# Will this change to a Trainium2 kernel pass its check?

The kernel runs 3 model parts in a row (bertb, ebf, cerebras) on the 8 cores of one Trainium2 chip. It is written with Tile and Bass and kept as a source tree under src/, which a build step joins into one file. The check builds it, runs it in the instruction-level simulator with the race detector on, and compares the outputs with a reference. The source before the change passes.

## The change

~~~diff
--- a/src/bertb/load.py
+++ b/src/bertb/load.py
@@ -8,9 +8,10 @@
     for key in ("b_q", "b_k", "b_v"):
         heads += [(key, i(key)[0:128], 128), (key + " c", i(key)[128:192], 64)]
     plain = [(key, i(key)[:], 128) for key in ("b_o", "g_a", "b_a", "b_up", "b_down", "g_m", "b_m")]
-    vec = Vectors(w, "b", w.arena.ring(7), heads + plain)
+    return Vectors(w, "b", heads + plain)
+def turn_vectors(w, vec):
+    vec.turn(w.arena.ring(7))
     vec.scaled("b_q scaled", "b_q", 2, SCALE)
-    return vec
 def start(w):
     x = w.ins["bertb_x"]
     raw = w.arena.tile("b.xn", [128, TOKENS // 128, 128 * BLOCKS])
--- a/src/cerebras/attention.py
+++ b/src/cerebras/attention.py
@@ -12,8 +12,8 @@
         lambda h, t: queries[:, h, :],
         lambda h: keys[:, h, :],
         lambda h, kt: values[:, kt, 128 * h:128 * (h + 1)],
+        lambda h, t: mask[:],
         done,
-        lambda h, t: mask[:],
     )
     return mix_t
 
--- a/src/cerebras/load.py
+++ b/src/cerebras/load.py
@@ -7,7 +7,7 @@
 def vectors(w):
     i = lambda key: w.ins["cerebras_" + key]
     keys = ("b_q", "b_k", "b_v", "g_a", "b_a", "b_o", "g_m", "b_m", "b_up", "b_down")
-    return Vectors(w, "c", w.arena.ring(7), [(key, i(key)[:], 128) for key in keys])
+    return Vectors(w, "c", [(key, i(key)[:], 128) for key in keys])
 def mask(w):
     p = np.arange(QUERIES)
     table = np.zeros((2, QUERIES, TOKENS), mybir.dt.np(BF16))
--- a/src/common/attend.py
+++ b/src/common/attend.py
@@ -1,46 +1,56 @@
-from src.common.linear import add_out, chain, copy_out
-from src.common.world import Act, Alu, Axis, BF16, F32
-def unit(w, cfg, rings, t, h, q, k, v, mix, bias=None):
-    nc, name, m, keys = w.nc, cfg.name, cfg.tile, cfg.keys
-    turn = t * cfg.heads + h
-    scores = rings["s"].tile([128, keys])
-    for lo in range(0, keys, 512):
-        hi = min(lo + 512, keys)
-        nc.tensor.matmul(scores[:m, lo:hi], q, k[:, lo:hi], start=True, stop=True)
-    stat = w.arena.tile(name + ".stat", [128, 4], F32, copy=turn % 4)
-    if bias is None:
-        source = scores[:m, :]
-        nc.vector.tensor_reduce(stat[:m, 0:1], source, Axis.X, Alu.max, negate=True)
-    else:
-        shifted = w.arena.tile(name + ".s", [128, keys], F32, copy=turn % 2)
-        source = shifted[:m, :]
-        nc.vector.tensor_tensor_reduce(source, scores[:m, :], bias, 1.0, -3.0e38, Alu.add, Alu.max, stat[:m, 1:2])
+from src.common.linear import chain, copy_out
+from src.common.world import Act, Alu, BF16, F32
+class Units:
+    def __init__(self, w, cfg, rings, q, k, v, bias, done):
+        self.w, self.cfg, self.rings = w, cfg, rings
+        self.q, self.k, self.v, self.bias, self.done = q, k, v, bias, done
+        self.p, self.pt, self.stat = {}, {}, {}
+    def tile(self, name, shape, dtype, copies, u):
+        return self.w.arena.tile(f"{self.cfg.name}.{name}", shape, dtype, copy=u % copies)
+    def scores(self, u):
+        cfg, nc, m = self.cfg, self.w.nc, self.cfg.tile
+        t, h = divmod(u, cfg.heads)
+        s = self.rings["s"].tile([128, cfg.keys])
+        for lo in range(0, cfg.keys, 512):
+            hi = min(lo + 512, cfg.keys)
+            nc.tensor.matmul(s[:m, lo:hi], self.q(h, t), self.k(h)[:, lo:hi], start=True, stop=True)
+        stat = self.stat[u] = self.tile("stat", [128, 4], F32, 4, u)
+        shifted = self.tile("s", [128, cfg.keys], F32, 2, u)
+        nc.vector.tensor_tensor_reduce(shifted[:m, :], s[:m, :], self.bias(h, t), 1.0, -3.0e38, Alu.add, Alu.max, stat[:m, 1:2])
         nc.vector.tensor_scalar(stat[:m, 0:1], stat[:m, 1:2], -1.0, None, Alu.mult)
-    p = w.arena.tile(name + ".p", [128, keys], copy=turn % 2)
-    nc.scalar.activation(p[:m, :], source, Act.Exp, bias=stat[:m, 0:1], accum_out=stat[:m, 2:3])
-    nc.vector.reciprocal(stat[:m, 3:4], stat[:m, 2:3])
-    tiles = keys // 128
-    pt = w.arena.tile(name + ".pt", [128, tiles, m], copy=turn % 2)
-    for lo in range(0, tiles, cfg.turn):
-        n = min(cfg.turn, tiles - lo)
-        turned = rings["t"].tile([128, n, m], BF16)
-        for i in range(n):
-            c = 128 * (lo + i)
-            nc.tensor.transpose(turned[:, i, :], p[:m, c:c + 128], w.identity[:m, :m])
-        copy_out(w, pt[:, lo:lo + n, :], turned[:])
-    out = rings["o"].tile([128, cfg.dim])
-    chain(nc, out[:m, :], [(pt[:, kt, :], v(kt)) for kt in range(tiles)])
-    nc.vector.tensor_scalar(mix, out[:m, :], stat[:m, 3:4], None, Alu.mult)
-def attend(w, cfg, rings, q, k, v, done, bias=None):
-    for t in range(cfg.tiles):
-        mix = w.arena.tile(cfg.name + ".mix", [128, cfg.heads * cfg.dim], copy=t % 2)
-        for h in range(cfg.heads):
-            view = mix[:cfg.tile, cfg.dim * h:cfg.dim * (h + 1)]
-            unit(w, cfg, rings, t, h, q(h, t), k(h), lambda kt: v(h, kt), view, bias and bias(h, t))
-        blocks = cfg.heads * cfg.dim // cfg.block
-        turned = rings["t"].tile([128, blocks, cfg.tile], BF16)
-        for b in range(blocks):
-            rows = mix[:cfg.tile, cfg.block * b:cfg.block * (b + 1)]
-            w.nc.tensor.transpose(turned[:cfg.block, b, :], rows, w.identity[:cfg.tile, :cfg.tile])
-        done(t, turned)
+        p = self.p[u] = self.tile("p", [128, cfg.keys], BF16, 2, u)
+        nc.scalar.activation(p[:m, :], shifted[:m, :], Act.Exp, bias=stat[:m, 0:1], accum_out=stat[:m, 2:3])
+    def turn(self, u):
+        cfg, nc, m = self.cfg, self.w.nc, self.cfg.tile
+        tiles = cfg.keys // 128
+        pt = self.pt[u] = self.tile("pt", [128, tiles, m], BF16, 2, u)
+        turned = self.rings["t"].tile([128, tiles, m], BF16)
+        for i in range(tiles):
+            nc.tensor.transpose(turned[:, i, :], self.p[u][:m, 128 * i:128 * (i + 1)], self.w.identity[:m, :m])
+        nc.vector.reciprocal(self.stat[u][:m, 3:4], self.stat[u][:m, 2:3])
+        copy_out(self.w, pt[:], turned[:])
+    def mix(self, u):
+        cfg, nc, m = self.cfg, self.w.nc, self.cfg.tile
+        t, h = divmod(u, cfg.heads)
+        if h == 0:
+            self.mixed = self.tile("mix", [128, cfg.heads * cfg.dim], BF16, 2, t)
+        out = self.rings["o"].tile([128, cfg.dim])
+        chain(nc, out[:m, :], [(self.pt[u][:, kt, :], self.v(h, kt)) for kt in range(cfg.keys // 128)])
+        nc.vector.tensor_scalar(self.mixed[:m, cfg.dim * h:cfg.dim * (h + 1)], out[:m, :], self.stat[u][:m, 3:4], None, Alu.mult)
+        if h == cfg.heads - 1:
+            blocks = cfg.heads * cfg.dim // cfg.block
+            turned = self.rings["t"].tile([128, blocks, m], BF16)
+            for b in range(blocks):
+                rows = self.mixed[:m, cfg.block * b:cfg.block * (b + 1)]
+                nc.tensor.transpose(turned[:cfg.block, b, :], rows, self.w.identity[:m, :m])
+            self.done(t, turned)
+def attend(w, cfg, rings, q, k, v, bias, done):
+    units, n = Units(w, cfg, rings, q, k, v, bias, done), cfg.tiles * cfg.heads
+    for step in range(n + 2):
+        if step < n:
+            units.scores(step)
+        if 1 <= step <= n:
+            units.turn(step - 1)
+        if step >= 2:
+            units.mix(step - 2)
 
--- a/src/common/exchange.py
+++ b/src/common/exchange.py
@@ -3,13 +3,13 @@
 from src.common.world import ALL, CORES
 POOL, SP = mybir.EngineType.Pool, mybir.EngineType.SP
 ARMS = 128
-def push(w, out, in_, **pattern):
+def push(w, out, in_, hold=False, **pattern):
     with w.tc.collective(replica_groups=ALL, shared_outs=[out], sems=1) as cc:
         (landed,) = cc.sems
         inc = cc.remote_dma_broadcast_einops(out, in_, remote_sem=landed, **pattern)
-        cc.wait_inc(landed, inc, acquire=[out])
+        cc.wait_inc(landed, inc, acquire=[out], block_collective=hold)
 def gather(w, every, mine):
-    push(w, every, mine, repeat="R p f -> S p R f")
+    push(w, every, mine, hold=True, repeat="R p f -> S p R f")
 class ToFirst:
     def __init__(self, w, every):
         self.w, self.every = w, every
--- a/src/common/vectors.py
+++ b/src/common/vectors.py
@@ -1,30 +1,28 @@
 from src.common.world import Alu, BF16, F32
 SPARE = 8
 class Vectors:
-    def __init__(self, w, name, ring, specs):
-        nc, self.first = w.nc, {}
-        rows = sum(v.shape[0] // width for _, v, width in specs)
-        self.w, self.free = w, rows
+    def __init__(self, w, name, specs):
+        self.w, self.name, self.first, self.stages = w, name, {}, []
+        rows = 0
+        for group in _groups(specs):
+            used = sum(n for *_, n in group)
+            stage = w.arena.tile(name + ".rows", [128, 128], copy=len(self.stages) % 2)
+            if any(width < 128 for _, _, width, _ in group):
+                w.nc.vector.memset(stage[:used, :], 0.0)
+            at = 0
+            for key, v, width, n in group:
+                w.nc.gpsimd.dma_start(out=stage[at:at + n, :width], in_=v.rearrange("(n p) -> n p", p=width))
+                self.first[key] = rows + at
+                at += n
+            self.stages.append((stage, rows, used))
+            rows += used
+        self.free = rows
         self.columns = w.arena.tile(name + ".vec", [128, rows + SPARE], F32)
-        base, group = 0, []
-        for spec in [*specs, None]:
-            n = spec[1].shape[0] // spec[2] if spec else 0
-            if spec is None or sum(g[3] for g in group) + n > 128:
-                used = sum(g[3] for g in group)
-                stage = w.arena.tile(name + ".rows", [128, 128], copy=base // 128 % 2)
-                if any(g[2] < 128 for g in group):
-                    nc.vector.memset(stage[:used, :], 0.0)
-                at = 0
-                for key, v, width, m in group:
-                    nc.gpsimd.dma_start(out=stage[at:at + m, :width], in_=v.rearrange("(n p) -> n p", p=width))
-                    self.first[key] = base + at
-                    at += m
-                turned = ring.tile([128, used], BF16)
-                nc.tensor.transpose(turned[:], stage[:used, :], w.identity[:used, :used])
-                nc.vector.tensor_copy(self.columns[:, base:base + used], turned[:])
-                base, group = base + used, []
-            if spec:
-                group.append((*spec, n))
+    def turn(self, ring):
+        for stage, base, used in self.stages:
+            turned = ring.tile([128, used], BF16)
+            self.w.nc.tensor.transpose(turned[:], stage[:used, :], self.w.identity[:used, :used])
+            self.w.nc.vector.tensor_copy(self.columns[:, base:base + used], turned[:])
     def scaled(self, key, source, n, factor):
         a, b = self.first[source], self.free
         self.w.nc.vector.tensor_scalar(self.columns[:, b:b + n], self.columns[:, a:a + n], factor, None, Alu.mult)
@@ -32,4 +30,14 @@
     def col(self, key, k=0, low=0, high=128):
         c = self.first[key] + k
         return self.columns[low:high, c:c + 1]
+def _groups(specs):
+    groups, used = [[]], 0
+    for key, v, width in specs:
+        n = v.shape[0] // width
+        if used + n > 128:
+            groups.append([])
+            used = 0
+        groups[-1].append((key, v, width, n))
+        used += n
+    return groups
 
--- a/src/ebf/attention.py
+++ b/src/ebf/attention.py
@@ -15,8 +15,8 @@
         lambda h, t: queries[h][:, m * t:m * (t + 1)],
         lambda h: keys[h],
         lambda h, kt: values[:, kt, 64 * h:64 * (h + 1)],
+        lambda h, t: bias[:, t, h, :],
         done,
-        lambda h, t: bias[:, t, h, :],
     )
     push(w, recv[:], mix_t[:], rearrange="R p c (S j) -> S p R c j")
     return recv
--- a/src/ebf/load.py
+++ b/src/ebf/load.py
@@ -12,7 +12,7 @@
     specs.append(("b_v", i("b_v")[:], 96))
     specs += [(key, i(key)[:], 128) for key in (*SIX, "b_in", "g_s", "b_s", "b_mup")]
     specs += [(key, i(key).rearrange("j n -> (j n)"), 128) for key in ("taps", "merge_taps")]
-    return Vectors(w, "e", w.arena.ring(7), specs)
+    return Vectors(w, "e", specs)
 def mask(w):
     table = np.ones((8, SEGMENTS, SPAN), mybir.dt.np(BF16))
     table[0, 0, :REACH] = 0
@@ -27,7 +27,7 @@
     n = 2 * TOKENS - 1
     padded = nc.dram_tensor("e_bias_rows", [3, n + 2], BF16)
     shifted = nc.dram_tensor("e_bias_shifted", [3, n + 2 - PIECE], BF16)
-    zero = w.arena.tile("e.rows", [128, 128])
+    zero = w.arena.tile("e.zero", [128, 2])
     nc.vector.memset(zero[:3, :2], 0.0)
     nc.gpsimd.dma_start(out=padded[:, 0:n + 2:n + 1], in_=zero[:3, 0:2])
     nc.gpsimd.dma_start(out=padded[:, 1:n + 1], in_=w.ins["ebf_pos_bias"][:, :])
--- a/src/ebf/plan.py
+++ b/src/ebf/plan.py
@@ -14,6 +14,7 @@
 ITEMS = [load.item() for load in LOADS] + [
     Item("e.rows", 256, "b.in", "b.proj", 2),
     Item("e.vec", 1024, "b.in", "e.mlp"),
+    Item("e.zero", 4, "b.in", "b.in"),
     Item("e.mask", 240, "b.in", "e.proj"),
     Item("e.diag", 21504, "b.up", "e.gate"),
     Item("e.diag3", 9216, "b.down", "e.merge"),
--- a/src/schedule.py
+++ b/src/schedule.py
@@ -46,6 +46,9 @@
     consts.make(w)
     b_vec = b_load.vectors(w)
     x_t = b_load.turn(w, x)
+    b_load.turn_vectors(w, b_vec)
+    e_vec = e_load.vectors(w)
+    c_vec = c_load.vectors(w)
     shifted = e_load.shifted_bias(w)
     mask = e_load.mask(w)
     causal = c_load.mask(w)
@@ -64,8 +67,8 @@
         maxima.step()
     own = b_qkv.own_tokens(w, x_t)
     recv = b_attention.attention(w, heads, b_vec, maxima)
-    e_vec = e_load.vectors(w)
-    c_vec = c_load.vectors(w)
+    e_vec.turn(w.arena.ring(2))
+    c_vec.turn(w.arena.ring(2))
     x1 = b_proj.proj(w, recv, own, b_vec)
     w.table(GELU)
     w.stream.advance("b.up")
@@ -78,9 +81,9 @@
     x = y[:, :, 64:160]
     w.stream.advance("e.in")
     mine, every = e_hand_in.start(w, x)
-    sent = b_out.send(w, y)
     ha, hg = e_hand_in.finish(w, mine, every, e_vec)
     w.stream.advance("e.qkv")
+    sent = b_out.send(w, y)
     q, k, v = e_qkv.qkv(w, ha, e_vec)
     w.stream.advance("e.att")
     recv = e_attention.attention(w, q, k, v, w.stream["e.bias"], e_vec)
~~~

## Review

Nothing has been printed yet beyond the diff. The diff moves the vector staging and b_out.send, pipelines the attention and adds a hold flag to the gather. The schedule sets the order in which the moved calls are issued. Which calls and stream phases surround b_load.vectors and the two moved vector loads?

~~~text
$ cat -n src/schedule.py | sed -n '1,80p'
1	from contextlib import ExitStack
2	from concourse import mybir
3	from src.bertb import attention as b_attention
4	from src.bertb import ffn as b_ffn
5	from src.bertb import load as b_load
6	from src.bertb import out as b_out
7	from src.bertb import plan as b_plan
8	from src.bertb import proj as b_proj
9	from src.bertb import qkv as b_qkv
10	from src.bertb.config import KEY_TILES
11	from src.cerebras import attention as c_attention
12	from src.cerebras import ffn as c_ffn
13	from src.cerebras import hand_in as c_hand_in
14	from src.cerebras import load as c_load
15	from src.cerebras import out as c_out
16	from src.cerebras import plan as c_plan
17	from src.cerebras import proj as c_proj
18	from src.cerebras import qkv as c_qkv
19	from src.common import consts
20	from src.common.arena import Arena
21	from src.common.stream import Stream
22	from src.common.world import EXP, GELU, World
23	from src.ebf import attention as e_attention
24	from src.ebf import gate as e_gate
25	from src.ebf import hand_in as e_hand_in
26	from src.ebf import load as e_load
27	from src.ebf import merge as e_merge
28	from src.ebf import mlp as e_mlp
29	from src.ebf import out as e_out
30	from src.ebf import plan as e_plan
31	from src.ebf import proj as e_proj
32	from src.ebf import qkv as e_qkv
33	from src.ebf.config import MERGE_TAPS, NEAR, SEGMENTS, TAPS, WIDE
34	PE, ACT, DVE = mybir.EngineType.PE, mybir.EngineType.Activation, mybir.EngineType.DVE
35	def run(tc, ins, outs):
36	    with ExitStack() as stack:
37	        w = World(tc, ins, outs)
38	        w.arena = Arena(w, stack, [*consts.ITEMS, *b_plan.ITEMS, *e_plan.ITEMS, *c_plan.ITEMS])
39	        w.stream = Stream(w, [*b_plan.LOADS, *e_plan.LOADS, *c_plan.LOADS])
40	        with tc.manual_schedule(engines={PE, ACT, DVE}):
41	            layers(w)
42	def layers(w):
43	    x = b_load.start(w)
44	    w.table(EXP)
45	    w.stream.advance("b.in")
46	    consts.make(w)
47	    b_vec = b_load.vectors(w)
48	    x_t = b_load.turn(w, x)
49	    shifted = e_load.shifted_bias(w)
50	    mask = e_load.mask(w)
51	    causal = c_load.mask(w)
52	    w.stream.advance("b.qkv")
53	    e_load.position_bias(w, shifted)
54	    w.stream.advance("b.qkv 2")
55	    heads = b_qkv.Heads(w, x_t, b_vec)
56	    heads.keys(0)
57	    heads.queries(0)
58	    maxima = b_attention.Maxima(w, heads)
59	    for part in (heads.keys, heads.queries):
60	        part(1)
61	        maxima.step()
62	    for t in range(KEY_TILES):
63	        heads.values(t)
64	        maxima.step()
65	    own = b_qkv.own_tokens(w, x_t)
66	    recv = b_attention.attention(w, heads, b_vec, maxima)
67	    e_vec = e_load.vectors(w)
68	    c_vec = c_load.vectors(w)
69	    x1 = b_proj.proj(w, recv, own, b_vec)
70	    w.table(GELU)
71	    w.stream.advance("b.up")
72	    diag = e_load.diagonals(w, e_vec, "e.diag", "taps", TAPS)
73	    hid = b_ffn.up(w, x1, b_vec)
74	    w.table(EXP)
75	    w.stream.advance("b.down")
76	    diag3 = e_load.diagonals(w, e_vec, "e.diag3", "merge_taps", MERGE_TAPS)
77	    y = b_ffn.down(w, hid, x1, b_vec)
78	    x = y[:, :, 64:160]
79	    w.stream.advance("e.in")
80	    mine, every = e_hand_in.start(w, x)
~~~

The schedule puts the two vector loads after b_attention.attention, at lines 66 to 68. PE, ACT and DVE are manually ordered, line 40. The diff also changes the ebf plan with the item e.zero. Which items, phases and copies does src/ebf/plan.py declare?

~~~text
$ cat -n src/ebf/plan.py | sed -n '1,51p'
1	from src.common.arena import Item
2	from src.common.stream import Load
3	LOADS = [
4	    Load("e.wk", "ebf_w_k", 768, 192, "b.qkv", "e.qkv", part=" 2"),
5	    Load("e.wq", "ebf_w_q", 768, 192, "b.qkv", "e.qkv", part=" 2"),
6	    Load("e.wv", "ebf_w_v", 768, 192, "b.qkv", "e.qkv", part=" 2"),
7	    Load("e.win", "ebf_w_in", 768, 3072, "b.qkv", "e.gate", part=" 2"),
8	    Load("e.wo", "ebf_w_o", 768, 768, "b.up", "e.proj", rows=96),
9	    Load("e.wout", "ebf_w_out", 1536, 768, "b.down", "e.gate"),
10	    Load("e.wmerge", "ebf_w_merge", 1536, 768, "e.qkv", "e.merge"),
11	    Load("e.wmup", "ebf_w_mup", 768, 1536, "e.gate", "e.mlp"),
12	    Load("e.wmdown", "ebf_w_mdown", 1536, 768, "e.gate", "e.mlp"),
13	]
14	ITEMS = [load.item() for load in LOADS] + [
15	    Item("e.rows", 256, "b.in", "b.proj", 2),
16	    Item("e.vec", 1024, "b.in", "e.mlp"),
17	    Item("e.mask", 240, "b.in", "e.proj"),
18	    Item("e.diag", 21504, "b.up", "e.gate"),
19	    Item("e.diag3", 9216, "b.down", "e.merge"),
20	    Item("e.bias", 18432, "b.qkv", "e.att"),
21	    Item("e.mine", 1152, "e.in", "e.in"),
22	    Item("e1.sq", 1152, "e.in", "e.in"),
23	    Item("e1.rstd", 384, "e.in", "e.in"),
24	    Item("e.every", 9216, "b.down", "e.in"),
25	    Item("e.ha", 9240, "e.in", "e.qkv"),
26	    Item("e.halo", 288, "e.in", "e.in"),
27	    Item("e.hg", 1440, "e.in", "e.gate"),
28	    Item("e.q", 816, "e.qkv", "e.att", 3),
29	    Item("e.k", 1536, "e.qkv", "e.att", 3),
30	    Item("e.v", 2304, "e.qkv", "e.att"),
31	    Item("e.s", 3072, "e.att", "e.att", 2),
32	    Item("e.p", 1536, "e.att", "e.att", 2),
33	    Item("e.pt", 1224, "e.att", "e.att", 2),
34	    Item("e.stat", 16, "e.att", "e.att", 4),
35	    Item("e.mix", 384, "e.att", "e.att", 2),
36	    Item("e.mixT", 1632, "e.att", "e.proj"),
37	    Item("e.recv", 1632, "e.att", "e.proj"),
38	    Item("e.both", 2880, "e.gate", "e.gate", 2),
39	    Item("e2.sq", 2880, "e.gate", "e.gate"),
40	    Item("e2.rstd", 480, "e.gate", "e.gate"),
41	    Item("e.prod", 2448, "e.gate", "e.gate"),
42	    Item("e.pair", 2448, "e.gate", "e.merge"),
43	    Item("e.merged", 2304, "e.merge", "e.merge"),
44	    Item("e.x2", 1152, "e.merge", "e.mlp"),
45	    Item("e.h2", 1152, "e.mlp", "e.mlp"),
46	    Item("e3.sq", 1152, "e.mlp", "e.mlp"),
47	    Item("e3.rstd", 384, "e.mlp", "e.mlp"),
48	    Item("e.hid", 2304, "e.mlp", "e.mlp"),
49	    Item("e.y", 1152, "e.mlp", "c.proj"),
50	    Item("e.all", 12288, "c.in", "c.att"),
51	]
~~~

The ebf plan has e.rows from b.in to b.proj with 2 copies and e.every from b.down to e.in, lines 15 and 24. The diff moves b_out.send past the e.qkv advance. Which phases hold the items that the bertb send and proj use?

~~~text
$ cat -n src/bertb/plan.py | sed -n '1,39p'
1	from src.common.arena import Item
2	from src.common.stream import Load
3	LOADS = [
4	    Load("b.wk", "bertb_w_k", 768, 192, "b.in", "b.qkv"),
5	    Load("b.wq", "bertb_w_q", 768, 192, "b.in", "b.qkv"),
6	    Load("b.wv", "bertb_w_v", 768, 192, "b.in", "b.qkv"),
7	    Load("b.woab", "bertb_w_o", 768, 768, "b.qkv", "b.proj", rows=128, group=192),
8	    Load("b.woc", "bertb_w_o", 768, 768, "b.qkv", "b.proj", rows=64, group=192, low=128),
9	    Load("b.wup", "bertb_w_up", 768, 3072, "b.qkv", "b.up"),
10	    Load("b.wdown", "bertb_w_down", 3072, 768, "b.qkv", "b.down"),
11	]
12	ITEMS = [load.item() for load in LOADS] + [
13	    Item("b.rows", 256, "b.in", "b.in", 2),
14	    Item("b.vec", 512, "b.in", "e.in"),
15	    Item("b.xn", 15360, "b.in", "b.in"),
16	    Item("b.xT", 15360, "b.in", "b.qkv"),
17	    Item("b.own", 1920, "b.qkv", "b.proj"),
18	    Item("b.q", 1280, "b.qkv", "b.att", 3),
19	    Item("b.k", 2560, "b.qkv", "b.att", 3),
20	    Item("b.v", 3900, "b.qkv", "b.att"),
21	    Item("b.low", 12, "b.qkv", "b.att", 4),
22	    Item("b.top", 10, "b.qkv", "b.att", 3),
23	    Item("b.pt", 1280, "b.att", "b.att", 3),
24	    Item("b.recip", 20, "b.att", "b.att", 2),
25	    Item("b.mix", 1920, "b.att", "b.att"),
26	    Item("b.mixT", 1280, "b.att", "b.proj", 2),
27	    Item("b.recv", 1280, "b.att", "b.proj", 2),
28	    Item("b.z", 1920, "b.proj", "b.proj"),
29	    Item("b1.sq", 1920, "b.proj", "b.proj"),
30	    Item("b1.rstd", 640, "b.proj", "b.proj"),
31	    Item("b.x1", 1920, "b.proj", "b.down"),
32	    Item("b.hid", 7680, "b.up", "b.down"),
33	    Item("b.z2", 1920, "b.down", "b.down"),
34	    Item("b2.sq", 1920, "b.down", "b.down"),
35	    Item("b2.rstd", 640, "b.down", "b.down"),
36	    Item("b.y", 1920, "b.down", "e.mlp"),
37	    Item("b.allA", 12288, "e.in", "e.gate"),
38	    Item("b.allB", 12288, "e.in", "e.gate"),
39	]
~~~

The bertb plan was opened for phases. The moved call b_out.send reads the output y and starts an exchange. Which tiles does src/bertb/out.py use?

~~~text
$ cat -n src/bertb/out.py | sed -n '1,18p'
1	from src.bertb.config import BLOCKS, SEGMENTS
2	from src.common.exchange import ToFirst
3	from src.common.rows import to_rows
4	PARTS = (("A", 0, 128), ("B", 128, 160))
5	def send(w, y):
6	    sent = []
7	    for tag, lo, hi in PARTS:
8	        every = w.arena.tile("b.all" + tag, [hi - lo, 8, 128 * BLOCKS])
9	        to_rows(w, w.arena.ring(0, 1), every[:, 0, :], [y[:, k, lo:hi] for k in range(BLOCKS)])
10	        sent.append(ToFirst(w, every))
11	    return sent
12	def store(w, sent):
13	    out = w.outs[0].rearrange("(s r i) n -> s i r n", s=SEGMENTS, r=8)
14	    for (_, lo, hi), rows in zip(PARTS, sent):
15	        def put(queue):
16	            for s in range(lo // 32, hi // 32):
17	                queue.dma_start(out=out[s], in_=rows.every[32 * s - lo:32 * s - lo + 32, :, :])
18	        rows.store(put)
~~~

The bertb send file was opened for its tiles. The exchange helpers get the new hold flag in the diff. How do push, gather and ToFirst use semaphores and waits at present?

~~~text
$ cat -n src/common/exchange.py | sed -n '1,33p'
1	from concourse import mybir
2	from concourse.replica_groups import get_cc_xor_peer_info
3	from src.common.world import ALL, CORES
4	POOL, SP = mybir.EngineType.Pool, mybir.EngineType.SP
5	ARMS = 128
6	def push(w, out, in_, **pattern):
7	    with w.tc.collective(replica_groups=ALL, shared_outs=[out], sems=1) as cc:
8	        (landed,) = cc.sems
9	        inc = cc.remote_dma_broadcast_einops(out, in_, remote_sem=landed, **pattern)
10	        cc.wait_inc(landed, inc, acquire=[out])
11	def gather(w, every, mine):
12	    push(w, every, mine, repeat="R p f -> S p R f")
13	class ToFirst:
14	    def __init__(self, w, every):
15	        self.w, self.every = w, every
16	        tc, slots = w.tc, [every[:, r, :] for r in range(1, CORES)]
17	        with tc.collective(replica_groups=ALL, shared_outs=slots, sems=1, stream="first", alternate_barrier_sems=True) as cc:
18	            self.cc, (self.landed,) = cc, cc.sems
19	            for arm in tc.SwitchCoreId([POOL], n=ARMS):
20	                r = arm.logical % CORES
21	                if r:
22	                    peer = get_cc_xor_peer_info(arm.logical, r)
23	                    cc.remote_dma(every[:, r, :], every[:, 0, :], remote_sem=self.landed, pid=peer.peer_pid,
24	                                  routing_id=peer.peer_routing_id, dma_engine_mask=peer.peer_dma_mask)
25	                else:
26	                    cc.wait_entry_barrier(synchronizes=slots)
27	    def store(self, put):
28	        tc, every = self.w.tc, self.every
29	        for arm in tc.SwitchCoreId([POOL, SP], n=ARMS):
30	            if arm.logical % CORES == 0:
31	                masks = [get_cc_xor_peer_info(arm.logical + r, r).peer_dma_mask for r in range(1, CORES)]
32	                self.cc.wait_inc(self.landed, sum(bin(m).count("1") for m in masks), acquire=[every[:, r, :] for r in range(1, CORES)])
33	                put(self.w.nc.sync)
~~~

The exchange helpers were opened for the semaphores and waits. The gather with the hold flag is likely called from the ebf hand-in. What does src/ebf/hand_in.py start, and what does its finish do?

~~~text
$ cat -n src/ebf/hand_in.py | sed -n '1,37p'
1	from src.common.exchange import gather
2	from src.common.norm import affine, normalize
3	from src.common.world import Act, at
4	from src.ebf.config import BLOCKS, OWN, PAD, REACH, SEGMENTS, SPAN, TOKENS
5	def start(w, x):
6	    mine = w.arena.tile("e.mine", [128, BLOCKS, OWN])
7	    every = w.arena.tile("e.every", [128, 8, BLOCKS * OWN])
8	    normalize(w, "e1", w.arena.ring(2, 3), x, mine[:])
9	    gather(w, every[:], mine[:].rearrange("p k t -> p (k t)"))
10	    return mine, every
11	def finish(w, mine, every, vec):
12	    nc = w.nc
13	    ha = w.arena.tile("e.ha", [128, BLOCKS, PAD + TOKENS + PAD])
14	    nc.gpsimd.memset(ha[:, :, 0:PAD + TOKENS + PAD:TOKENS + 1], 0.0)
15	    for k in range(BLOCKS):
16	        out = ha[:, k, PAD:PAD + TOKENS].rearrange("p (s r i) -> p r s i", s=SEGMENTS, r=8)
17	        source = every[:, :, OWN * k:OWN * (k + 1)].rearrange("p r (s i) -> p r s i", s=SEGMENTS)
18	        if k % 3 == 2:
19	            nc.scalar.activation(out, source, Act.Identity, bias=vec.col("b_a", k), scale=vec.col("g_a", k))
20	        else:
21	            affine(w, out, source, vec.col("g_a", k), vec.col("b_a", k))
22	    hg = w.arena.tile("e.hg", [128, BLOCKS, SEGMENTS, SPAN])
23	    halo = w.arena.tile("e.halo", [128, BLOCKS * SEGMENTS, 2, REACH])
24	    groups = every[:].rearrange("p r (g i) -> p (r g) i", i=32)
25	    n = BLOCKS * SEGMENTS
26	    r = w.rank(nc.vector)
27	    turn = 8 * n - 1
28	    before = nc.s_assert_within((r * n + 7 * n - 1) % turn, 0, 7 * n)
29	    after = nc.s_assert_within((r * n + n) % turn, 0, 7 * n)
30	    nc.vector.tensor_copy(halo[:, :, 0, :], groups[:, at(before, n), 32 - REACH:32])
31	    nc.vector.tensor_copy(halo[:, :, 1, :], groups[:, at(after, n), 0:REACH])
32	    for k in range(BLOCKS):
33	        gain, bias = vec.col("g_g", k), vec.col("b_g", k)
34	        affine(w, hg[:, k, :, REACH:REACH + 32], mine[:, k, :].rearrange("p (s i) -> p s i", s=SEGMENTS), gain, bias)
35	        edge = hg[:, k, :, :].rearrange("p s (a b) -> p s a b", b=REACH)[:, :, 0:10:9, :]
36	        affine(w, edge, halo[:, SEGMENTS * k:SEGMENTS * (k + 1), :, :], gain, bias)
37	    return ha, hg
~~~

The hand-in of ebf was opened for its exchange. The keyword block_collective is new in the diff for the wait. Where does the library define block_collective, and what does it do to other collectives?

~~~text
$ grep -rnE block_collective lib/concourse
(library or docs, not printed)
~~~

The grep pointed to lib/concourse/tile.py lines 607 to 806 for block_collective. The flag makes the wait run on Pool. How does wait_inc order the wait, the acquire and the close of the collective?

~~~text
$ cat -n lib/concourse/tile.py | sed -n '675,754p'
(library or docs, not printed)
~~~

The collective class was opened from line 675 to line 754. The rest of its text continues from line 755 of lib/concourse/tile.py. What is executed, and what is held, when block_collective is set?

~~~text
$ cat -n lib/concourse/tile.py | sed -n '755,834p'
(library or docs, not printed)
~~~

Those tile.py lines make a wait with the flag run on Pool and hold the collective's later sends. The vectors now allocate stages before any turn, and the copies are counted in the plan. How many rows and groups does src/ebf/load.py declare?

~~~text
$ cat -n src/ebf/load.py | sed -n '1,52p'
1	import numpy as np
2	from concourse import bass, mybir
3	from src.common.vectors import Vectors
4	from src.common.world import Alu, BF16, at
5	from src.ebf.config import PIECE, REACH, SEGMENTS, SPAN, TOKENS, WIDE
6	SIX = ("g_a", "b_a", "b_o", "g_g", "b_g", "b_out", "b_merge", "g_m", "b_m", "b_mdown")
7	def vectors(w):
8	    i = lambda key: w.ins["ebf_" + key]
9	    specs = []
10	    for key in ("b_q", "b_k"):
11	        specs += [(key + "ab", i(key)[0:128], 128), (key + "c", i(key)[128:192], 64)]
12	    specs.append(("b_v", i("b_v")[:], 96))
13	    specs += [(key, i(key)[:], 128) for key in (*SIX, "b_in", "g_s", "b_s", "b_mup")]
14	    specs += [(key, i(key).rearrange("j n -> (j n)"), 128) for key in ("taps", "merge_taps")]
15	    return Vectors(w, "e", w.arena.ring(7), specs)
16	def mask(w):
17	    table = np.ones((8, SEGMENTS, SPAN), mybir.dt.np(BF16))
18	    table[0, 0, :REACH] = 0
19	    table[7, SEGMENTS - 1, -REACH:] = 0
20	    source = w.nc.inline_tensor(table.reshape(8, SEGMENTS * SPAN), name="e_mask_table")
21	    out = w.arena.tile("e.mask", [128, SEGMENTS * SPAN])
22	    row = source[at(w.rank(w.nc.gpsimd), 1), :].flatten()
23	    w.nc.gpsimd.dma_start(out=out[:], in_=row.partition_broadcast(128))
24	    return out
25	def shifted_bias(w):
26	    nc = w.nc
27	    n = 2 * TOKENS - 1
28	    padded = nc.dram_tensor("e_bias_rows", [3, n + 2], BF16)
29	    shifted = nc.dram_tensor("e_bias_shifted", [3, n + 2 - PIECE], BF16)
30	    zero = w.arena.tile("e.rows", [128, 128])
31	    nc.vector.memset(zero[:3, :2], 0.0)
32	    nc.gpsimd.dma_start(out=padded[:, 0:n + 2:n + 1], in_=zero[:3, 0:2])
33	    nc.gpsimd.dma_start(out=padded[:, 1:n + 1], in_=w.ins["ebf_pos_bias"][:, :])
34	    nc.gpsimd.dma_start(out=shifted[:, :], in_=padded[:, at(PIECE - w.half(nc.gpsimd) * PIECE, n + 2 - PIECE)])
35	    return shifted
36	def _rows(shifted, x, n):
37	    return bass.AP(tensor=shifted[0:1, x:x + 1].tensor, offset=x, ap=[[1, n], [shifted.shape[1], 3], [1, TOKENS]])
38	def position_bias(w, shifted):
39	    out, copies = w.arena.tile("e.bias", [102, 4, 3, TOKENS]), []
40	    for r in range(8):
41	        for s in range(SEGMENTS):
42	            low = 51 * (r % 2) + PIECE * s
43	            x = 753 - PIECE - 256 * s - 32 * r
44	            n = PIECE - 1
45	            copies.append((out[low:low + n, r // 2, :, :], _rows(shifted, x, n)))
46	            copies.append((out[low + n:low + n + 1, r // 2, :, :], _rows(shifted, x + n, 1)))
47	    w.stream.put("e.bias", out, copies)
48	def diagonals(w, vec, name, key, taps):
49	    out = w.arena.tile(name, [128, taps * WIDE, 128])
50	    for n in range(taps * WIDE):
51	        w.nc.vector.tensor_scalar(out[:, n, :], w.identity[:], vec.col(key, n), None, Alu.mult)
52	    return out
~~~

The ebf specs add to 246 rows if g_s, b_s and b_mup have 12 rows, in two groups of 126 and 120, and the plan gives e.rows two copies. Does the bertb attention leave bank 2 open when the vector turn runs?

~~~text
$ cat -n src/bertb/attention.py | sed -n '1,80p'
1	from src.bertb.config import CHUNKS, DIM, HALF, HEADS, KEY_TILES, QUERY_TILES
2	from src.common.exchange import push
3	from src.common.world import Act, Alu, Axis, BF16, F32
4	class Maxima:
5	    def __init__(self, w, heads):
6	        self.w, self.heads, self.ring = w, heads, w.arena.ring(0, 1, 2)
7	        self.todo = [(h, t, c) for h in range(HEADS) for t in range(QUERY_TILES) for c in range(len(CHUNKS))]
8	        self.rows = 0
9	        self.unit = 0
10	    def step(self):
11	        if not self.todo:
12	            return
13	        nc, (h, t, c) = self.w.nc, self.todo.pop(0)
14	        a, b = CHUNKS[c]
15	        if c == 0:
16	            self.low = self.w.arena.tile("b.low", [128, len(CHUNKS)], F32, copy=self.unit % 4)
17	            self.unit += 1
18	            if t == 0:
19	                self.top = self.w.arena.tile("b.top", [128, QUERY_TILES], copy=h)
20	        s = self.ring.tile([128, b - a])
21	        nc.tensor.matmul(s[:], self.heads.q[h][:, 128 * t:128 * (t + 1)], self.heads.k[h][:, a:b], start=True, stop=True)
22	        nc.vector.tensor_reduce(self.low[:, c:c + 1], s[:], Axis.X, Alu.max, negate=True)
23	        if c == len(CHUNKS) - 1:
24	            nc.vector.tensor_reduce(self.top[:, t:t + 1], self.low[:], Axis.X, Alu.min)
25	            if t == QUERY_TILES - 1:
26	                self._row(h)
27	    def _row(self, h):
28	        nc = self.w.nc
29	        row = self.ring.tile([1, HALF], BF16)
30	        for t in range(QUERY_TILES):
31	            nc.tensor.transpose(row[:, 128 * t:128 * (t + 1)], self.top[:, t:t + 1], self.w.identity[:])
32	        nc.vector.tensor_copy(self.heads.q[h][DIM:DIM + 1, :], row[:])
33	        self.rows += 1
34	    def head(self, h):
35	        while self.rows <= h:
36	            self.step()
37	def weigh(w, heads, ring, h, kt, turn):
38	    nc = w.nc
39	    s = ring.tile([128, 2, 512])
40	    for i in range(2):
41	        nc.tensor.matmul(s[:, i, :320], heads.k[h][:, 128 * kt:128 * (kt + 1)], heads.q[h][:, 320 * i:320 * (i + 1)], start=True, stop=True)
42	    p = w.arena.tile("b.pt", [128, HALF], copy=turn % 3)
43	    nc.scalar.activation(p[:].rearrange("p (i q) -> p i q", i=2), s[:, :, :320], Act.Exp)
44	    return p
45	def mix_in(w, heads, out, p, h, kt):
46	    for t in range(QUERY_TILES):
47	        w.nc.tensor.matmul(out[:, t, :], p[:, 128 * t:128 * (t + 1)], heads.v[:, kt, h, :],
48	                           start=kt == 0 and t == 0, stop=kt == KEY_TILES - 1, skip_group_check=True)
49	def divide(w, out, mix, h):
50	    recip = w.arena.tile("b.recip", [128, QUERY_TILES], F32, copy=h % 2)
51	    w.nc.vector.reciprocal(recip[:], out[:, :, DIM])
52	    wide = recip[:, :, None].broadcast_to([128, QUERY_TILES, DIM])
53	    w.nc.vector.tensor_tensor(mix[:, :, DIM * h:DIM * (h + 1)], out[:, :, :DIM], wide, Alu.mult)
54	def send(w, mix, part, lo, hi, vec):
55	    n = hi - lo
56	    turned = w.arena.ring(0).tile([128, HALF], BF16) if part == 0 else w.arena.ring(1).tile([128, HALF], BF16)
57	    for t in range(QUERY_TILES):
58	        w.nc.tensor.transpose(turned[:n, 128 * t:128 * (t + 1)], mix[:, t, lo:hi], w.identity[:])
59	    out = w.arena.tile("b.mixT", [n, HALF], copy=part)
60	    w.nc.vector.tensor_scalar(out[:], turned[:n, :], vec.col("b_v", part, 0, n), None, Alu.add)
61	    recv = w.arena.tile("b.recv", [n, 8, HALF // 8], copy=part)
62	    push(w, recv[:], out[:], rearrange="R p (S j) -> S p R j")
63	    return recv
64	def attention(w, heads, vec, maxima):
65	    ring = w.arena.ring(3, 5)
66	    mix = w.arena.tile("b.mix", [128, QUERY_TILES, HEADS * DIM])
67	    received = []
68	    for h in range(HEADS):
69	        maxima.head(h)
70	        out = w.arena.ring(7).tile([128, QUERY_TILES, DIM + 1])
71	        before = None
72	        for kt in range(KEY_TILES):
73	            p = weigh(w, heads, ring, h, kt, KEY_TILES * h + kt)
74	            maxima.step()
75	            if kt % 2:
76	                maxima.step()
77	            if before is not None:
78	                mix_in(w, heads, out, before, h, kt - 1)
79	            before = p
80	        mix_in(w, heads, out, before, h, KEY_TILES - 1)
~~~

The bertb attention lines 1 to 80 keep maxima in banks 0 to 2. The moved send still precedes e_qkv.qkv. Which tiles does src/ebf/qkv.py use, and does it start a collective?

~~~text
$ cat -n src/ebf/qkv.py | sed -n '1,38p'
1	from concourse import bass
2	from src.common.linear import add_out, chain, copy_out
3	from src.common.world import at
4	from src.ebf.config import BLOCKS, PAD, PIECE, QUERIES, SEGMENTS, TOKENS, Attention
5	PARTS = ((0, 128, "ab"), (128, 192, "c"))
6	def windows(base):
7	    return bass.AP(tensor=base.tensor, offset=base.offset, ap=[base.ap[0], [32, 8], [256, SEGMENTS], [1, PIECE]])
8	def qkv(w, ha, vec):
9	    nc = w.nc
10	    w_q, w_k, w_v = (w.stream["e.w" + key] for key in "qkv")
11	    ring = w.arena.ring(0, 1, 2, 3, 4, 5)
12	    queries = [w.arena.tile("e.q", [128, QUERIES], copy=h) for h in range(3)]
13	    keys = [w.arena.tile("e.k", [128, TOKENS], copy=h) for h in range(3)]
14	    for t in (*queries, *keys):
15	        nc.gpsimd.memset(t[64:, :], 0.0)
16	    values = w.arena.tile("e.v", [128, TOKENS // 128, 192])
17	    for n, (lo, hi, part) in enumerate(PARTS):
18	        m = hi - lo
19	        for c in range(0, TOKENS, 384):
20	            out = ring.tile([128, 384])
21	            chain(nc, out[:m, :], [(w_k[:, k, lo:hi], ha[:, k, PAD + c:PAD + c + 384]) for k in range(BLOCKS)])
22	            for lo64 in range(0, m, 64):
23	                add_out(w, keys[2 * n + lo64 // 64][:64, c:c + 384], out[lo64:lo64 + 64, :], vec.col("b_k" + part, 0, lo64, lo64 + 64))
24	    h = w.half(nc.tensor)
25	    for n, (lo, hi, part) in enumerate(PARTS):
26	        m = hi - lo
27	        out = ring.tile([128, QUERIES])
28	        chain(nc, out[:m, :], [(w_q[:, k, lo:hi], windows(ha[:, k, at(h * PIECE, 1)])) for k in range(BLOCKS)])
29	        pieces = lambda ap: ap.rearrange("p (n j) -> p n j", j=PIECE)
30	        for lo64 in range(0, m, 64):
31	            to = pieces(queries[2 * n + lo64 // 64][:64, :])[:, :, ::-1]
32	            add_out(w, to, pieces(out[lo64:lo64 + 64, :]), vec.col("b_q" + part, 0, lo64, lo64 + 64), Attention.scale)
33	    for t in range(TOKENS // 128):
34	        out = ring.tile([128, 192])
35	        c = PAD + 128 * t
36	        chain(nc, out[:], [(ha[:, k, c:c + 128], w_v[:, k, :]) for k in range(BLOCKS)])
37	        copy_out(w, values[:, t, :], out[:])
38	    return queries, keys, values
~~~

src/ebf/qkv.py lines 8 to 38 start no collective, and the send stays ahead of that call, as before the change. Row counts of g_s, b_s and b_mup are likely 12 each. Does the changed kernel pass the check?

## Verdict

1. The change splits vector loads from turns, pipelines attend, holds the gather wait on Pool and moves b_out.send.
2. Stages: turning each group at once guarded e.rows; now two copies do. ebf has likely 246 rows in two groups, 126 and 120 (likely 12 rows each for g_s, b_s, b_mup), and e.vec has room for 1024 / 4 = 256 columns, against 246 + 8 spare. e.rows (b.in to b.proj) and e.vec start at b.in; b.rows is turned before the b.qkv advance. e.zero keeps the bias padding off e.rows.
3. attend: p[u] and p[u-1] use two copies, as do pt[u-1] and pt[u-2]; stat has four. Each PSUM tile is emptied within its own step.
4. Bank 2 at the vector turn: Maxima uses banks 0 to 2 (lines 4 to 33), but its reads are issued earlier on DVE, in manual order.
5. Held wait: by the docstring of wait_inc in tile.py, a wait with block_collective=True executes on Pool; in push each core's own send precedes the wait, so the send that the peers count is not behind it. That readers follow the executed wait is likely, and open.
6. b_out.send: b.allA and b.allB span e.in to e.gate, b.y to e.mlp; the send moves past hand_in.finish and the e.qkv advance, and finish starts no collective.
7. The hold weighs most; it likely delays Pool without a cycle.

Forecast: passes.

## The check

~~~text
tile_stack_bertb_ebf_cerebras.py: 41 modules, 1312 lines
Relative error of output 0 in the simulator: 5.174e-03
Relative error of output 1 in the simulator: 7.061e-03
Relative error of output 2 in the simulator: 7.553e-03
1 passed
~~~

## What the pass rests on

The kernel passed with relative errors of 5.2e-03 to 7.6e-03. Its vectors now load two ebf groups into two copies of e.rows before either is turned, so the copy index may carry the safety. What do the docs say of a tile placed over another that is still read later?

~~~text
$ grep -rnE 'overlap|offset=|tile slot|releas.*tile|deadlock' docs
(library or docs, not printed)
~~~

The docs were searched for the placement rules. Tiles of the arena come from pools with one buffer and an explicit offset, src/common/arena.py line 46. Where does lib/concourse/tile.py treat overlap, offset and release of pool tiles?

~~~text
$ grep -rnE 'overlap|offset: |waiting for tile|[Rr]elease.*(tile|slot)|use.after|stale' lib/concourse/tile.py
(library or docs, not printed)
~~~

The docs grep pointed to docs/trainium-docs/programming-models/02-tile.md lines 48 to 65, and the grep of lib/concourse/tile.py printed no rule for offsets. A page that holds the rule for overlapping offsets can help to tell what the pass rests on. What does that page say of a tile written later while an older one is still read?

~~~text
$ cat -n docs/trainium-docs/programming-models/02-tile.md | sed -n '26,72p'
(library or docs, not printed)
~~~

The section on tile offsets was opened for its wait rule. The same page names releases at line 246, where a release depends on all accessors. Which stage decides between a cycle and a stale read?

~~~text
$ cat -n docs/trainium-docs/programming-models/02-tile.md | sed -n '232,300p'
(library or docs, not printed)
~~~

The page 02-tile.md, in its offset section, says a tile's first write waits for the last use of tiles written earlier on its bytes, and it places tile releases before scheduling. It did not settle each stage. The choice of e.zero over e.rows is then the buffer to remove. Does that shut the order of DVE and PE into a cycle?

The separate item e.zero in src/ebf/plan.py keeps the padding tile off e.rows, which now holds the first ebf stage from e_load.vectors until e_vec.turn after the attention. With e.rows again, the DVE memset of zero must wait for the PE transpose of that stage. DVE and PE are in manual order: the memset stands ahead of the DVE work of the attention, while the transpose stands behind the PE work that needs it. The cycle should make Tile's scheduler refuse the build.

~~~diff
--- a/src/ebf/load.py
+++ b/src/ebf/load.py
@@ -27,7 +27,7 @@
     n = 2 * TOKENS - 1
     padded = nc.dram_tensor("e_bias_rows", [3, n + 2], BF16)
     shifted = nc.dram_tensor("e_bias_shifted", [3, n + 2 - PIECE], BF16)
-    zero = w.arena.tile("e.zero", [128, 2])
+    zero = w.arena.tile("e.rows", [128, 2])
     nc.vector.memset(zero[:3, :2], 0.0)
     nc.gpsimd.dma_start(out=padded[:, 0:n + 2:n + 1], in_=zero[:3, 0:2])
     nc.gpsimd.dma_start(out=padded[:, 1:n + 1], in_=w.ins["ebf_pos_bias"][:, :])
~~~

Deadlock at the build: Tile's scheduler likely reports the memset of zero in src/ebf/load.py waiting for the release of the first e.rows stage, and no core runs.

~~~text
tile_stack_bertb_ebf_cerebras.py: 41 modules, 1312 lines
E   concourse.bass_interp.DeadlockException: Deadlock detected!
E   Tile c_wk_386_3094 (needed by I-4560, InstRemoteWaitInc from src/common/stream.py:46) is waiting for a slot of tag 'offset=92160 bytes=9216 bufs=1 align_bytes=32' of pool 'arena' (bufs=1); live tiles on the bytes of that tag's free slots: e_win_38_391.
E   Tile c_wq_387_3101 (needed by I-4565, InstRemoteWaitInc from src/common/stream.py:46) is waiting for a slot of tag 'offset=101376 bytes=9216 bufs=1 align_bytes=32' of pool 'arena' (bufs=1); live tiles on the bytes of that tag's free slots: e_win_38_391.
E   Tile c_wdown_393_3188 (needed by I-4585, InstRemoteWaitInc from src/common/stream.py:46) is waiting for a slot of tag 'offset=73728 bytes=18432 bufs=1 align_bytes=32' of pool 'arena' (bufs=1); live tiles on the bytes of that tag's free slots: e_win_38_391.
E   Tile b_recv_180_1000 (needed by I-1002, InstRemoteDMABroadcastHostgenTriggerAnt from src/common/exchange.py:7) is waiting for a slot of tag 'offset=116992 bytes=1280 bufs=1 align_bytes=32' of pool 'arena' (bufs=1); live tiles on the bytes of that tag's free slots: b_xT_10_154.
E   Tile e_wout_228_1488 (needed by I-4540, InstRemoteWaitInc from src/common/stream.py:46) is waiting for a slot of tag 'offset=0 bytes=18432 bufs=1 align_bytes=32' of pool 'arena' (bufs=1); live tiles on the bytes of that tag's free slots: b_wup_32_298.
E   Tile e_rows_27_276 (needed by I-277, InstMemset from src/ebf/load.py:31) is waiting for a slot of tag 'offset=180928 bytes=32 bufs=1 align_bytes=32' of pool 'arena' (bufs=1); live tiles on the bytes of that tag's free slots: e_rows_22_239.
E   Tile e_wo_217_1218 (needed by I-4535, InstRemoteWaitInc from src/common/stream.py:46) is waiting for a slot of tag 'offset=150528 bytes=12288 bufs=1 align_bytes=32' of pool 'arena' (bufs=1); live tiles on the bytes of that tag's free slots: b_k_42_404, b_k_43_405, b_k_44_406, b_woc_31_293.
E   Tile bank0_64_534 (needed by I-535, InstMatmult from src/bertb/attention.py:21) is waiting for a slot of tag 'offset=0 bytes=2048 bufs=1 align_bytes=32' of pool 'banks' (bufs=1); all of that tag's slots are held by bank0_56_491.
E   Tile e_ha_244_1743 (needed by I-1744, InstMemset from src/ebf/hand_in.py:14) is waiting for a slot of tag 'offset=36864 bytes=9248 bufs=1 align_bytes=32' of pool 'arena' (bufs=1); live tiles on the bytes of that tag's free slots: b_wdown_33_308.
E   Tile e_q_252_2089 (needed by I-2095, InstMemset from src/ebf/qkv.py:15) is waiting for a slot of tag 'offset=53312 bytes=832 bufs=1 align_bytes=32' of pool 'arena' (bufs=1); live tiles on the bytes of that tag's free slots: b_wdown_33_308.
E   Tile e_q_253_2090 (needed by I-2096, InstMemset from src/ebf/qkv.py:15) is waiting for a slot of tag 'offset=54144 bytes=832 bufs=1 align_bytes=32' of pool 'arena' (bufs=1); live tiles on the bytes of that tag's free slots: b_wdown_33_308.
E   Tile e_q_254_2091 (needed by I-2097, InstMemset from src/ebf/qkv.py:15) is waiting for a slot of tag 'offset=54976 bytes=832 bufs=1 align_bytes=32' of pool 'arena' (bufs=1); live tiles on the bytes of that tag's free slots: b_wdown_33_308.
E   Tile e_k_255_2092 (needed by I-2098, InstMemset from src/ebf/qkv.py:15) is waiting for a slot of tag 'offset=46144 bytes=1536 bufs=1 align_bytes=32' of pool 'arena' (bufs=1); live tiles on the bytes of that tag's free slots: b_wdown_33_308.
E   Tile e_k_256_2093 (needed by I-2099, InstMemset from src/ebf/qkv.py:15) is waiting for a slot of tag 'offset=47680 bytes=1536 bufs=1 align_bytes=32' of pool 'arena' (bufs=1); live tiles on the bytes of that tag's free slots: b_wdown_33_308.
E   Tile e_k_257_2094 (needed by I-2100, InstMemset from src/ebf/qkv.py:15) is waiting for a slot of tag 'offset=49216 bytes=1536 bufs=1 align_bytes=32' of pool 'arena' (bufs=1); live tiles on the bytes of that tag's free slots: b_wdown_33_308.
E   If the tiles on a line above must be live at the same time, raise bufs= for their tag or give some of them another tag.
E   If tiles on the same bytes must be live at the same time, give one of them other bytes, for example with offset= or a larger ring window.
Core 0 deadlocked waiting for tile slot c_wk_386_3094 (space=SB, bytes=1179648, tag=Some("offset=92160 bytes=9216 bufs=1 align_bytes=32_arena_95")) in I-4560
Core 0 deadlocked waiting for tile slot c_wq_387_3101 (space=SB, bytes=1179648, tag=Some("offset=101376 bytes=9216 bufs=1 align_bytes=32_arena_95")) in I-4565
Core 0 deadlocked waiting for tile slot c_wdown_393_3188 (space=SB, bytes=2359296, tag=Some("offset=73728 bytes=18432 bufs=1 align_bytes=32_arena_95")) in I-4585
Core 0 deadlocked waiting for tile slot b_recv_180_1000 (space=SB, bytes=163840, tag=Some("offset=116992 bytes=1280 bufs=1 align_bytes=32_arena_95")) in I-1002
Core 0 deadlocked waiting for tile slot e_wout_228_1488 (space=SB, bytes=2359296, tag=Some("offset=0 bytes=18432 bufs=1 align_bytes=32_arena_95")) in I-4540
Core 0 deadlocked waiting for tile slot e_rows_27_276 (space=SB, bytes=4096, tag=Some("offset=180928 bytes=32 bufs=1 align_bytes=32_arena_95")) in I-277
Core 0 deadlocked waiting for tile slot e_wo_217_1218 (space=SB, bytes=1572864, tag=Some("offset=150528 bytes=12288 bufs=1 align_bytes=32_arena_95")) in I-4535
Core 0 deadlocked waiting for tile slot bank0_64_534 (space=PSUM, bytes=262144, tag=Some("offset=0 bytes=2048 bufs=1 align_bytes=32_banks_98")) in I-535
Core 0 deadlocked waiting for tile slot e_ha_244_1743 (space=SB, bytes=1183744, tag=Some("offset=36864 bytes=9248 bufs=1 align_bytes=32_arena_95")) in I-1744
Core 0 deadlocked waiting for tile slot e_q_252_2089 (space=SB, bytes=106496, tag=Some("offset=53312 bytes=832 bufs=1 align_bytes=32_arena_95")) in I-2095
Core 0 deadlocked waiting for tile slot e_q_253_2090 (space=SB, bytes=106496, tag=Some("offset=54144 bytes=832 bufs=1 align_bytes=32_arena_95")) in I-2096
Core 0 deadlocked waiting for tile slot e_q_254_2091 (space=SB, bytes=106496, tag=Some("offset=54976 bytes=832 bufs=1 align_bytes=32_arena_95")) in I-2097
Core 0 deadlocked waiting for tile slot e_k_255_2092 (space=SB, bytes=196608, tag=Some("offset=46144 bytes=1536 bufs=1 align_bytes=32_arena_95")) in I-2098
Core 0 deadlocked waiting for tile slot e_k_256_2093 (space=SB, bytes=196608, tag=Some("offset=47680 bytes=1536 bufs=1 align_bytes=32_arena_95")) in I-2099
Core 0 deadlocked waiting for tile slot e_k_257_2094 (space=SB, bytes=196608, tag=Some("offset=49216 bytes=1536 bufs=1 align_bytes=32_arena_95")) in I-2100
(cores stuck: [0]; every core's waits and its program are in check.log)
1 failed
~~~

## Why

In the changed schedule, `e_load.vectors` fills the first `e.rows` stage before `shifted_bias`, and `e_vec.turn` transposes it on PE after `b_attention.attention`; the padding tile has its own item, `e.zero`. With `e.rows` put back in that one line of `src/ebf/load.py`, Tile's scheduler stopped the build: the memset at line 31 waited for bytes held by the live tile `e_rows_22_239`. In the manual order, the memset precedes the attention's DVE work, and the transpose follows the attention's PE work, which needs that DVE work. The runs do not isolate the held gather, the pipelined `attend` or the moved `b_out.send`.

Here the build failed when the padding memset came between the fill of a stage on its bytes and that stage's transpose behind the attention; it held when the padding came before that fill, or had other bytes.

Read before the verdict: src/schedule.py:1-80, src/ebf/plan.py:1-51, src/bertb/plan.py:1-39, src/bertb/out.py:1-18, src/common/exchange.py:1-33, src/ebf/hand_in.py:1-37, lib/concourse/tile.py:675-754, lib/concourse/tile.py:755-834, src/ebf/load.py:1-52, src/bertb/attention.py:1-80, src/ebf/qkv.py:1-38.
